# Will this change to a Trainium2 kernel pass its check?

The kernel runs 3 model parts in a row (gpt2xl, stablelm, starcoder3) on the 8 cores of one Trainium2 chip. It is written with Tile and Bass and kept as a source tree under src/, which a build step joins into one file. The check builds it, runs it in the instruction-level simulator with the race detector on, and compares the outputs with a reference. The source before the change passes.

## The change

~~~diff
--- a/src/common/gemm.py
+++ b/src/common/gemm.py
@@ -1,25 +1,44 @@
+from concourse import mybir
 def chain(m, s, out, bank, pairs, *ready):
     m.pe.wait(*ready, *bank.freed)
     n = len(pairs)
     for k, (lhsT, rhs) in enumerate(pairs):
         inst = m.nc.tensor.matmul(out, lhsT, rhs, start=k == 0, stop=k == n - 1)
     mark = m.pe.tick(inst)
+    _listed(m, s, [bank], pairs)
+    return mark
+def _listed(m, s, banks, pairs):
     seen = set()
-    for t in (bank.f32, *(t for pair in pairs for t in pair)):
+    for t in (*(bank.f32 for bank in banks), *(t for pair in pairs for t in pair)):
         if t.tensor.name not in seen:
             seen.add(t.tensor.name)
             s.last(m.pe, t)
-    return mark
 def twins(m, s, rows, cols, bank, pairs, *ready):
     parts = [bank.f32[a:a + rows, 0:cols] for a in (0, 64)]
     m.pe.wait(*ready, *bank.freed)
     n = len(pairs)
     for k, (lhsT, rhs) in enumerate(pairs):
         inst = m.nc.tensor.matmul(parts[k % 2], lhsT, rhs, start=k < 2, stop=k >= n - 2, tile_position=(0, 64 * (k % 2)))
-    mark, seen = m.pe.tick(inst), set()
-    for t in (bank.f32, *(t for pair in pairs for t in pair)):
-        if t.tensor.name not in seen:
-            seen.add(t.tensor.name)
-            s.last(m.pe, t)
+    mark = m.pe.tick(inst)
+    _listed(m, s, [bank], pairs)
     return parts, mark
+def beside(m, s, rows, cols, banks, chains, *ready):
+    outs = [bank.f32[a:a + rows, 0:cols] for bank, a in zip(banks, (0, 64))]
+    m.pe.wait(*ready, *banks[0].freed, *banks[1].freed)
+    n = len(chains[0])
+    for k in range(n):
+        for g in range(2):
+            lhsT, rhs = chains[g][k]
+            inst = m.nc.tensor.matmul(outs[g][:, 0:rhs.shape[-1]], lhsT, rhs, start=k == 0, stop=k == n - 1, tile_position=(0, 64 * g))
+    mark = m.pe.tick(inst)
+    _listed(m, s, banks, [*chains[0], *chains[1]])
+    return outs, mark
+def summed(m, s, out, low, high, tmp, mark, bank):
+    m.act.wait(mark)
+    a = m.act.tick(m.nc.scalar.copy(tmp, low))
+    m.dve.wait(a)
+    d = m.dve.tick(m.nc.vector.tensor_tensor(out, tmp, high, mybir.AluOpType.add))
+    bank.freed = (a, d)
+    s.last(m.act, tmp, bank.f32)
+    s.last(m.dve, out, tmp, bank.f32)
 
--- a/src/gpt2xl/finish.py
+++ b/src/gpt2xl/finish.py
@@ -5,15 +5,17 @@
 ALU = mybir.AluOpType
 def run(m, s, blocks, banks, chunks, after=None):
     lo, n = 16 * c.place(blocks[0]), 16 * len(blocks)
-    for i, (a, size) in enumerate(chunks):
-        bank = banks[i % len(banks)]
-        ps = bank.f32[lo:lo + n, 0:size]
-        pairs = [(rows_of(m, 16 * j, n), m.recv[b][:, a:a + size]) for j, b in enumerate(blocks)]
-        m.dve.wait(gemm.chain(m, s, ps, bank, pairs))
-        mark = m.dve.tick(m.nc.vector.tensor_tensor(m.y0[lo:lo + n, a:a + size], ps, m.xres[lo:lo + n, a:a + size], ALU.add))
-        bank.freed = (mark,)
-        s.last(m.dve, bank.f32, m.xres, m.y0)
-        if after:
-            mark = after(i, a, size, mark)
+    for i in range(0, len(chunks), 2):
+        pair, use = chunks[i:i + 2], [banks[(i + g) % len(banks)] for g in range(2)]
+        chains = [[(rows_of(m, 16 * j, n), m.recv[b][:, a:a + size]) for j, b in enumerate(blocks)] for a, size in pair]
+        outs, read = gemm.beside(m, s, n, 512, use, chains)
+        for g, (a, size) in enumerate(pair):
+            m.dve.wait(read)
+            out, x = m.y0[lo:lo + n, a:a + size], m.xres[lo:lo + n, a:a + size]
+            mark = m.dve.tick(m.nc.vector.tensor_tensor(out, x, outs[g][:, 0:size], ALU.add))
+            use[g].freed = (mark,)
+            s.last(m.dve, use[g].f32, m.xres, m.y0)
+            if after:
+                mark = after(i + g, a, size, mark)
     return mark
 
--- a/src/schedule.py
+++ b/src/schedule.py
@@ -103,32 +103,29 @@
         with section(m, f"down2_{n}") as s:
             if not n:
                 weights(m, s, [(m.wo3, "starcoder3_w_o")])
-            down2.chunk(m, s, 0, n, m.bank[n])
+            down2.chunk(m, s, n, m.bank[n])
         if n % 2:
             enter3.gather_parts(m, x, n // 2)
     down2.scatter(m, x, 0)
-    with section(m, "rows3") as s:
+    with section(m, "down2_4") as s:
         m.act.tick(m.nc.scalar.activation(m.warm, m.minus_half, mybir.ActivationFunctionType.Exp))
         s.last(m.act, m.warm, m.minus_half)
-        for n in range(4):
-            down2.chunk(m, s, 1, n, m.bank[4 + n])
-        warm.keep(m, s, m.bank[3], 12)
-        mark = enter3.rows(m, s, m.bank[0:4])
-        ready = enter3.centre(m, s, mark)
+        for n in range(2):
+            down2.short_chunks(m, s, n, m.bank[4 + 2 * n:6 + 2 * n])
+    down2.scatter(m, x, 1)
+def starcoder3(m, x):
+    stablelm_down(m, x)
+    with section(m, "project3") as s:
+        warm.keep(m, s, m.bank[7], 8)
+        ready = enter3.centre(m, s, enter3.rows(m, s, m.bank[0:4]))
         warm.keep(m, s, m.bank[7], 6)
-    return ready
-def starcoder3(m, x):
-    ready = stablelm_down(m, x)
-    down2.scatter(m, x, 1)
-    with section(m, "project3") as s:
         h3 = enter3.turn(m, s, ready, m.bank[0])
         warm.keep(m, s, m.bank[7], 5)
         project3.run(m, s, h3, m.bank[1])
-        output3.residual(m, s)
     project3.scatter(m, x)
     with section(m, "finish2") as s:
-        for n in range(4):
-            down2.finish(m, s, n, m.bank[2 + n])
+        for n in range(2):
+            down2.finish(m, s, n, m.bank[2 + 2 * n:4 + 2 * n])
         warm.keep(m, s, m.bank[7], 6)
     down2.send(m, x)
     with section(m, "scores3") as s:
--- a/src/stablelm/down.py
+++ b/src/stablelm/down.py
@@ -4,12 +4,18 @@
 from src.stablelm import config as c
 ALU = mybir.AluOpType
 OWN = slice(64, 96)
-def chunk(m, s, j, n, bank):
-    a, rows = 512 * n, 64 if j else 128
-    ps = bank.f32[0:rows, :]
-    pairs = [(m.hid2[0:c.frows(f), f, 128 * j:128 * j + rows], m.wd2[0:c.frows(f), f, a:a + 512]) for f in range(c.FT)]
-    out = m.part2[2][0:rows, a:a + 512] if j else m.part2[n // 2][:, a % 1024:a % 1024 + 512]
-    flip.copied(m, s, (m.dve, m.act)[n % 2], out, ps, gemm.chain(m, s, ps, bank, pairs), bank)
+def chunk(m, s, n, bank):
+    a = 512 * n
+    ps = bank.f32[:, 0:512]
+    pairs = [(m.hid2[0:c.frows(f), f, 0:128], m.wd2[0:c.frows(f), f, a:a + 512]) for f in range(c.FT)]
+    mark = gemm.chain(m, s, ps, bank, pairs)
+    flip.copied(m, s, (m.dve, m.act)[n % 2], m.part2[n // 2][:, a % 1024:a % 1024 + 512], ps, mark, bank)
+def short_chunks(m, s, n, banks):
+    cols = [slice(1024 * n + 512 * g, 1024 * n + 512 * g + 512) for g in range(2)]
+    chains = [[(m.hid2[0:c.frows(f), f, 128:192], m.wd2[0:c.frows(f), f, cols[g]]) for f in range(c.FT)] for g in range(2)]
+    outs, mark = gemm.beside(m, s, 64, 512, banks, chains)
+    for g, line in enumerate((m.dve, m.act)):
+        flip.copied(m, s, line, m.part2[2][0:64, cols[g]], outs[g], mark, banks[g])
 def pad(m, s):
     m.pool.settle()
     m.pool.tick(m.nc.gpsimd.memset(m.part2[2][64:128, :], 0.0))
@@ -18,18 +24,23 @@
     for n in range(2) if not j else (2,):
         out = m.recv2[0][:, 1024 * n:1024 * n + 1024] if not j else m.recv2[1]
         x.scatter(out, m.part2[n], "R (S a) n -> S (R a) n")
-def finish(m, s, n, bank):
-    nc, a, y, one = m.nc, 512 * n, m.y0[OWN, :], m.ident[OWN, OWN]
-    ps, cut = bank.f32[OWN, :], min(512, c.DIN - 512 * n)
-    m.pe.wait(*bank.freed)
-    for j in range(2):
-        nc.tensor.matmul(ps, rows_of(m, 16 * j, 32), m.recv2[j][:, a:a + 512], start=not j, stop=False)
-    if cut < 512:
-        nc.tensor.matmul(ps[:, cut:512], one, y[:, 0:512 - cut], start=False, stop=False)
-    m.act.wait(m.pe.tick(nc.tensor.matmul(ps[:, 0:cut], one, y[:, a:a + cut], start=False, stop=True)))
-    bank.freed = (m.act.tick(nc.scalar.copy(m.y1[OWN, a:a + 512], ps)),)
-    s.last(m.pe, bank.f32, m.pick, m.ident, m.y0, *m.recv2)
-    s.last(m.act, bank.f32, m.y1)
+def finish(m, s, n, banks):
+    y, one = m.y0[OWN, :], m.ident[OWN, OWN]
+    outs = [bank.f32[a:a + 32, :] for bank, a in zip(banks, (0, 64))]
+    m.pe.wait(*banks[0].freed, *banks[1].freed)
+    for g in range(2):
+        a, at = 1024 * n + 512 * g, (0, 64 * g)
+        for j in range(2):
+            m.nc.tensor.matmul(outs[g], rows_of(m, 16 * j, 32), m.recv2[j][:, a:a + 512], start=not j, stop=False, tile_position=at)
+        cut = min(512, c.DIN - a)
+        at = (64, 64 * g)
+        if cut < 512:
+            m.nc.tensor.matmul(outs[g][:, cut:512], one, y[:, 0:512 - cut], start=False, stop=False, tile_position=at)
+        inst = m.nc.tensor.matmul(outs[g][:, 0:cut], one, y[:, a:a + cut], start=False, stop=True, tile_position=at)
+        m.act.wait(m.pe.tick(inst))
+        banks[g].freed = (m.act.tick(m.nc.scalar.copy(m.y1[OWN, a:a + 512], outs[g])),)
+    s.last(m.pe, m.pick, m.ident, m.y0, *m.recv2, *(b.f32 for b in banks))
+    s.last(m.act, m.y1, *(b.f32 for b in banks))
 def send(m, x):
     x.gather(m.y1all, m.y1[OWN, :], "R (j a) n -> S (j R a) n", j=2)
 def store(m):
--- a/src/starcoder3/enter.py
+++ b/src/starcoder3/enter.py
@@ -10,22 +10,25 @@
     x.gather(m.y0odd, m.y0[65:80:2, :], "R p n -> S (R p) n")
 def rows(m, s, banks):
     nc, one, odd = m.nc, m.ident[0:24, 0:24], m.y0odd[0:24, :]
-    for n, bank in enumerate(banks):
-        a = 512 * n
-        ps, cut = bank.f32[0:24, :], min(512, 1600 - a)
-        m.pe.wait(*bank.freed)
-        half = slice(a % 1024, a % 1024 + 512)
-        nc.tensor.matmul(ps, rows_of(m, 0, 24), m.p16[n // 2][:, half], start=True, stop=False)
-        nc.tensor.matmul(ps, m.pick8, m.p8[n // 2][:, half], start=False, stop=False)
-        if cut < 512:
-            nc.tensor.matmul(ps[:, cut:512], one, odd[:, 0:512 - cut], start=False, stop=False)
-        m.act.wait(m.pe.tick(nc.tensor.matmul(ps[:, 0:cut], one, odd[:, a:a + cut], start=False, stop=True)))
-        s.last(m.pe, bank.f32, m.pick, m.pick8, m.p16[n // 2], m.p8[n // 2], m.y0odd, m.ident)
-        mark = m.act.tick(nc.scalar.copy(m.x3[:, a:a + 512], ps))
-        bank.freed = (mark,)
-        s.last(m.act, bank.f32, m.x3)
-        m.dve.wait(mark)
-        mark = m.dve.tick(nc.vector.bn_stats(m.st3[:, n, :], m.x3[:, a:a + 512]))
+    for n in range(2):
+        outs = [bank.f32[a:a + 24, :] for bank, a in zip(banks[2 * n:2 * n + 2], (0, 64))]
+        m.pe.wait(*banks[2 * n].freed, *banks[2 * n + 1].freed)
+        for k, (lhsT, t) in enumerate(((rows_of(m, 0, 24), m.p16[n]), (m.pick8, m.p8[n]))):
+            for g in range(2):
+                nc.tensor.matmul(outs[g], lhsT, t[:, 512 * g:512 * g + 512], start=not k, stop=False, tile_position=(0, 64 * g))
+        for g in range(2):
+            a = 1024 * n + 512 * g
+            cut, at = min(512, 1600 - a), (0, 64 * g)
+            if cut < 512:
+                nc.tensor.matmul(outs[g][:, cut:512], one, odd[:, 0:512 - cut], start=False, stop=False, tile_position=at)
+            inst = nc.tensor.matmul(outs[g][:, 0:cut], one, odd[:, a:a + cut], start=False, stop=True, tile_position=at)
+            m.act.wait(m.pe.tick(inst))
+            mark = m.act.tick(nc.scalar.copy(m.x3[:, a:a + 512], outs[g]))
+            banks[2 * n + g].freed = (mark,)
+            m.dve.wait(mark)
+            mark = m.dve.tick(nc.vector.bn_stats(m.st3[:, 2 * n + g, :], m.x3[:, a:a + 512]))
+        s.last(m.pe, m.pick, m.pick8, m.p16[n], m.p8[n], m.y0odd, m.ident, *(b.f32 for b in banks[2 * n:2 * n + 2]))
+        s.last(m.act, m.x3, *(b.f32 for b in banks[2 * n:2 * n + 2]))
     s.last(m.dve, m.x3, m.st3)
     return mark
 def centre(m, s, mark):
--- a/src/starcoder3/output.py
+++ b/src/starcoder3/output.py
@@ -1,23 +1,16 @@
-from concourse import mybir
 from src.common import gemm
 from src.starcoder3 import config as c
-ALU = mybir.AluOpType
 def run(m, s, bank):
     v, marks = m.nc.vector, []
     for g in range(2):
         src = m.mixall.rearrange("p c (g t x) -> p g x c t", g=2, t=3)[:, g]
         marks.append(m.dve.tick(v.tensor_copy(m.mixc[:, 12 * g:12 * g + 12, :].rearrange("p x (c t) -> p x c t", c=8), src)))
     s.last(m.dve, m.mixall, m.mixc)
-    (low, high), mark = gemm.twins(m, s, 24, 384, bank, [(m.mixc[:, h, :], m.wo3[:, h, :]) for h in range(24)], *marks)
-    m.dve.wait(mark)
-    m.dve.wait(m.dve.tick(v.tensor_tensor(m.y3f, low, m.x3b, ALU.add)))
-    mark = m.dve.tick(v.tensor_tensor(m.y3, high, m.y3f, ALU.add))
-    bank.freed = (mark,)
-    s.last(m.dve, m.y3, m.y3f, m.x3b, bank.f32)
+    one = m.ident[0:24, 0:24]
+    pairs = [(one, m.x3own), (one, m.bo3w)] + [(m.mixc[:, h, :], m.wo3[:, h, :]) for h in range(24)]
+    (low, high), mark = gemm.twins(m, s, 24, 384, bank, pairs, *marks)
+    gemm.summed(m, s, m.y3, low, high, m.y3low, mark, bank)
     return marks[0]
-def residual(m, s):
-    m.pool.tick(m.nc.gpsimd.tensor_tensor(m.x3b, m.x3own, m.bo3w, ALU.add))
-    s.last(m.pool, m.x3b, m.x3own, m.bo3w)
 def send(m, x):
     x.gather(m.y2, m.y3, "R t n -> S t R n")
     m.nc.sync.dma_start(m.outs[2], m.y2.rearrange("t r n -> t (r n)"))
--- a/src/starcoder3/plan.py
+++ b/src/starcoder3/plan.py
@@ -15,8 +15,8 @@
     m.xhat3 = p("xhat3", "D", 14336, [24, 2048])
     m.y3 = p("y3", "D", 0, [24, 384])
     m.x3own = p("x3own", "D", 1024, [24, 384])
-    m.x3b = p("x3b", "H", 0, [24, 384], F32)
-    m.y3f = p("y3f", "H", 1536, [24, 384], F32)
+    m.q3low = p("q3low", "H", 0, [24, 448], F32)
+    m.y3low = p("y3low", "H", 1792, [24, 384], F32)
     m.mixc = p("mixc", "D", 18432, [128, 24, 24])
     m.h3T = p("h3T", "G", 8192, [128, c.KT, 24])
     m.q3 = p("q3", "B", 0, [24, 448], F32)
--- a/src/starcoder3/project.py
+++ b/src/starcoder3/project.py
@@ -1,14 +1,9 @@
-from concourse import mybir
 from src.common import gemm
 from src.starcoder3 import config as c
-ALU = mybir.AluOpType
 def run(m, s, ready, bank):
-    (low, high), mark = gemm.twins(m, s, 24, 448, bank, [(m.h3T[:, k, :], m.w3[:, k, :]) for k in range(c.KT)], ready)
-    m.dve.wait(mark)
-    m.dve.wait(m.dve.tick(m.nc.vector.tensor_tensor(m.q3, low, m.b3w, ALU.add)))
-    mark = m.dve.tick(m.nc.vector.tensor_tensor(m.q3, high, m.q3, ALU.add))
-    bank.freed = (mark,)
-    s.last(m.dve, m.q3, m.b3w, bank.f32)
+    pairs = [(m.h3T[:, k, :], m.w3[:, k, :]) for k in range(c.KT)] + [(m.ident[0:24, 0:24], m.b3w)]
+    (low, high), mark = gemm.twins(m, s, 24, 448, bank, pairs, ready)
+    gemm.summed(m, s, m.q3, low, high, m.q3low, mark, bank)
 def scatter(m, x):
     x.scatter(m.q72, m.q3[:, 0:384].rearrange("t (h e) -> t h e", h=3), "R (S t) h e -> S (R t h) e")
     x.scatter(m.kn, m.q3[:, 384:416], "R (S t) n -> S t (R n)")
~~~

## Review

The diff moves the calls enter3.rows and enter3.centre from the section rows3 of stablelm_down into project3, after down2.scatter of part 1, renames what is left of rows3 to down2_4, and deletes output3.residual. This read of src/schedule.py around that hunk asks which sections, scatters and weight loads stand before and after the moved work, and which banks each of them is handed.

~~~text
$ cat -n src/schedule.py | sed -n '66,145p'
66	        down.run(m, s, b, banks)
67	    exchanges.scatter_part(m, x, b)
68	def gpt2xl_down(m, x):
69	    low, high = m.bank[0:4], m.bank[4:8]
70	    for b in range(3):
71	        block(m, x, b, (high, low)[b % 2])
72	    centred = {}
73	    def sums(s):
74	        mark = finish.run(m, s, (0, 1), low, c2.STATS, enter2.statistics(m, s))
75	        centred[0] = enter2.centre(m, s, mark)
76	    block(m, x, 3, low, sums)
77	    with section(m, "turn2") as s:
78	        enter2.turn(m, s, centred[0], m.bank[0])
79	    enter2.gather(m, x)
80	    enter3.gather_residual(m, x)
81	    exchanges.send_y0(m, x, 0)
82	    block(m, x, 4, high)
83	    exchanges.store_y0(m, 0)
84	    block(m, x, 5, low)
85	def stablelm_up(m, x):
86	    with section(m, "hidden_a") as s:
87	        for f in range(3):
88	            hidden2.run(m, s, f, m.bank[4 + 2 * (f % 2):6 + 2 * (f % 2)])
89	    with section(m, "finish_b") as s:
90	        finish.run(m, s, (2, 3, 4, 5), m.bank[0:4], c1.CHUNKS)
91	    exchanges.send_y0(m, x, 1)
92	    with section(m, "hidden_b") as s:
93	        names = ((m.w3[:, :, 0:384], "w_q"), (m.w3[:, :, 384:416], "w_k"), (m.w3[:, :, 416:448], "w_v"))
94	        weights(m, s, [(t, "starcoder3_" + name) for t, name in names])
95	        wide = lambda name: m.ins["starcoder3_" + name][None, :].partition_broadcast(24)
96	        m.stream.load(s, m.b3w, [(m.b3w[:, a:a + n], wide(name)) for a, name, n in ((0, "b_q", 384), (384, "b_k", 32), (416, "b_v", 32))])
97	        m.stream.load(s, m.bo3w, [(m.bo3w, wide("b_o"))])
98	        for f in range(3, c2.FT):
99	            hidden2.run(m, s, f, m.bank[4 + 2 * (f % 2):6 + 2 * (f % 2)])
100	        down2.pad(m, s)
101	def stablelm_down(m, x):
102	    for n in range(4):
103	        with section(m, f"down2_{n}") as s:
104	            if not n:
105	                weights(m, s, [(m.wo3, "starcoder3_w_o")])
106	            down2.chunk(m, s, 0, n, m.bank[n])
107	        if n % 2:
108	            enter3.gather_parts(m, x, n // 2)
109	    down2.scatter(m, x, 0)
110	    with section(m, "rows3") as s:
111	        m.act.tick(m.nc.scalar.activation(m.warm, m.minus_half, mybir.ActivationFunctionType.Exp))
112	        s.last(m.act, m.warm, m.minus_half)
113	        for n in range(4):
114	            down2.chunk(m, s, 1, n, m.bank[4 + n])
115	        warm.keep(m, s, m.bank[3], 12)
116	        mark = enter3.rows(m, s, m.bank[0:4])
117	        ready = enter3.centre(m, s, mark)
118	        warm.keep(m, s, m.bank[7], 6)
119	    return ready
120	def starcoder3(m, x):
121	    ready = stablelm_down(m, x)
122	    down2.scatter(m, x, 1)
123	    with section(m, "project3") as s:
124	        h3 = enter3.turn(m, s, ready, m.bank[0])
125	        warm.keep(m, s, m.bank[7], 5)
126	        project3.run(m, s, h3, m.bank[1])
127	        output3.residual(m, s)
128	    project3.scatter(m, x)
129	    with section(m, "finish2") as s:
130	        for n in range(4):
131	            down2.finish(m, s, n, m.bank[2 + n])
132	        warm.keep(m, s, m.bank[7], 6)
133	    down2.send(m, x)
134	    with section(m, "scores3") as s:
135	        past, new = m.bank[1:3], m.bank[3]
136	        turned = rotary3.key(m, s)
137	        views, marks = scores3.past_scores(m, s, rotary3.query(m, s, m.bank[0]), past)
138	        new_mark = scores3.new_scores(m, s, rotary3.key_columns(m, s, m.bank[4], turned), new)
139	        m.sp.wait(new_mark)
140	        warm.keep(m, s, m.bank[7], 2)
141	    exchanges.store_y0(m, 1)
142	    with section(m, "values3") as s:
143	        mark = scores3.minus_max(m, s, views, marks, new_mark, new, past, m.bank[0])
144	        warm.keep(m, s, m.bank[7], 2)
145	        marks = scores3.exponentials(m, s, views, mark, new, past)
~~~

src/schedule.py shows finish.run at lines 74 and 90, output3.residual at 127, and the loads of b3w and bo3w at 96 to 97. The diff replaces x3b and y3f with q3low and y3low in pool H; this read of src/starcoder3/plan.py asks for the dtypes of b3w, bo3w and x3own and the offsets of these tiles.

~~~text
$ cat -n src/starcoder3/plan.py | sed -n '1,60p'
1	from src.common.arena import F32
2	from src.starcoder3 import config as c
3	def place(m):
4	    p = m.arena.place
5	    m.KT3 = p("KT3", "A", 24576, [128, c.PAIRS, c.NJ, 128])
6	    m.Kn = p("Kn", "E", 0, [128, c.PAIRS, c.NJ, 128])
7	    m.V3 = p("V3", "E", 0, [128, c.PAIRS, c.NJ, 128])
8	    m.y0odd = p("y0odd", "B", 16896, [64, 1600])
9	    m.w3 = p("w3", "B", 20800, [128, c.KT, 448])
10	    m.wo3 = p("wo3", "C", 0, [128, c.KT, 384])
11	    m.p16 = [p(f"p16{n}", "D", 2048 * n, [128, 1024]) for n in range(2)]
12	    m.p8 = [p(f"p8{n}", "D", 4096 + 2048 * n, [64, 1024]) for n in range(2)]
13	    m.y2 = p("y2", "E", 0, [24, 8, 384])
14	    m.x3 = p("x3", "D", 8192, [24, c.D])
15	    m.xhat3 = p("xhat3", "D", 14336, [24, 2048])
16	    m.y3 = p("y3", "D", 0, [24, 384])
17	    m.x3own = p("x3own", "D", 1024, [24, 384])
18	    m.x3b = p("x3b", "H", 0, [24, 384], F32)
19	    m.y3f = p("y3f", "H", 1536, [24, 384], F32)
20	    m.mixc = p("mixc", "D", 18432, [128, 24, 24])
21	    m.h3T = p("h3T", "G", 8192, [128, c.KT, 24])
22	    m.q3 = p("q3", "B", 0, [24, 448], F32)
23	    m.q72 = p("q72", "B", 1792, [72, 128], F32)
24	    m.kn = p("kn", "B", 2304, [3, 256], F32)
25	    m.vn = p("vn", "B", 3328, [3, 256], F32)
26	    m.vnb = p("vnb", "B", 4352, [3, 256])
27	    m.turn = [p(f"turn{i}", "B", 4864 + 512 * i, [72, 128], F32) for i in range(2)]
28	    m.turn += [p(f"turn{i}", "D", i * 1024, [3, 256], F32) for i in (2, 3)]
29	    m.qr = p("qr", "B", 5888, [72, 128])
30	    m.kr = p("kr", "B", 6144, [3, 256])
31	    m.qT3 = p("qT3", "B", 6656, [128, 72])
32	    m.kT3 = p("kT3", "B", 6816, [128, 2, 3])
33	    m.mx3 = [p(f"mx3{i}", "B", 6848 + 160 * i, [128, 72]) for i in range(3)]
34	    m.snb = p("snb", "B", 7328, [3, 72])
35	    m.diag = p("diag", "B", 7488, [72, 72])
36	    m.neg72 = p("neg72", "B", 7648, [72, 1], F32)
37	    m.bo3w = p("bo3w", "B", 7680, [24, 384])
38	    m.P3 = p("P3", "G", 0, [128, c.NJ, c.NS])
39	    m.pnew = p("pnew", "G", 1600, [3, 72])
40	    m.mixT3 = p("mixT3", "G", 1792, [128, 72])
41	    m.rs = p("rs", "G", 1984, [128, 72], F32)
42	    m.mixall = p("mixall", "G", 2304, [128, 8, 72])
43	    m.b3w = p("b3w", "F", 17792, [24, 448])
44	    m.gained3 = p("gained3", "D", 4096, [128, c.KT, 24], F32)
45	    m.mv3 = p("mv3", "K", 2272, [24, 4], F32)
46	    m.cosb = p("cosb", "K", 3040, [72, 64])
47	    m.sinb = p("sinb", "K", 3168, [72, 64])
48	    m.ss = p("ss", "K", 3296, [72, 2, 64], F32)
49	    m.st3 = p("st3", "K", 1952, [24, 6, 6], F32)
50	    m.pick8 = p("pick8", "K", 3808, [64, 24])
51	    m.mask3 = p("mask3", "K", 3872, [3, 2, 3, 12])
~~~

The plan shows b3w, bo3w and x3own with no dtype argument, x3own at D 1024 inside p16[0], and x3b and y3f at H 0 and H 1536; the diff puts q3low and y3low at H 0 and H 1792 instead. This grep over src asks which other tiles stand in pools H and D, and at which bytes.

~~~text
$ grep -rnE '"[HDK]",|"H"|psum|PSUM|bank = |\.bank\b = ' src
src/main.py:22:    m.bank = m.arena.bank
src/starcoder3/plan.py:11:    m.p16 = [p(f"p16{n}", "D", 2048 * n, [128, 1024]) for n in range(2)]
src/starcoder3/plan.py:12:    m.p8 = [p(f"p8{n}", "D", 4096 + 2048 * n, [64, 1024]) for n in range(2)]
src/starcoder3/plan.py:14:    m.x3 = p("x3", "D", 8192, [24, c.D])
src/starcoder3/plan.py:15:    m.xhat3 = p("xhat3", "D", 14336, [24, 2048])
src/starcoder3/plan.py:16:    m.y3 = p("y3", "D", 0, [24, 384])
src/starcoder3/plan.py:17:    m.x3own = p("x3own", "D", 1024, [24, 384])
src/starcoder3/plan.py:18:    m.x3b = p("x3b", "H", 0, [24, 384], F32)
src/starcoder3/plan.py:19:    m.y3f = p("y3f", "H", 1536, [24, 384], F32)
src/starcoder3/plan.py:20:    m.mixc = p("mixc", "D", 18432, [128, 24, 24])
src/starcoder3/plan.py:28:    m.turn += [p(f"turn{i}", "D", i * 1024, [3, 256], F32) for i in (2, 3)]
src/starcoder3/plan.py:44:    m.gained3 = p("gained3", "D", 4096, [128, c.KT, 24], F32)
src/starcoder3/plan.py:45:    m.mv3 = p("mv3", "K", 2272, [24, 4], F32)
src/starcoder3/plan.py:46:    m.cosb = p("cosb", "K", 3040, [72, 64])
src/starcoder3/plan.py:47:    m.sinb = p("sinb", "K", 3168, [72, 64])
src/starcoder3/plan.py:48:    m.ss = p("ss", "K", 3296, [72, 2, 64], F32)
src/starcoder3/plan.py:49:    m.st3 = p("st3", "K", 1952, [24, 6, 6], F32)
src/starcoder3/plan.py:50:    m.pick8 = p("pick8", "K", 3808, [64, 24])
src/starcoder3/plan.py:51:    m.mask3 = p("mask3", "K", 3872, [3, 2, 3, 12])
src/common/arena.py:18:        self.f32 = nc.alloc_psum_tensor(f"bank{n}", [P, 512], F32)[:]
src/common/arena.py:26:        self.bank = [Bank(nc, n) for n in range(8)]
src/common/tables.py:4:    m.ident = p("ident", "K", 0, [128, 128])
src/common/tables.py:5:    m.mask_qk = p("mask_qk", "K", 256, [128, 128])
src/common/tables.py:6:    m.mask_kq = p("mask_kq", "K", 512, [128, 128])
src/common/tables.py:7:    m.ones = p("ones", "K", 768, [128, 128])
src/common/tables.py:8:    m.cols1 = p("cols1", "K", 1024, [128, 64], F32)
src/common/tables.py:9:    m.cols2 = p("cols2", "K", 1280, [128, 80], F32)
src/common/tables.py:10:    m.pick = p("pick", "K", 4032, [128, 112])
src/common/tables.py:11:    m.minus_half = p("minus_half", "K", 1792, [128, 1], F32)
src/common/tables.py:12:    m.zeros = p("zeros", "K", 1600, [128, 64])
src/common/tables.py:13:    m.warm = p("warm", "K", 1728, [128, 1], F32)
src/common/tables.py:14:    m.stage2 = p("stage2", "H", 768, [80, 128])
src/gpt2xl/project.py:25:        bank = banks[n]
src/gpt2xl/plan.py:5:    m.hT = [p(f"hT{h}", "D", h * 9984, [128, c.KT, c.HALF]) for h in range(2)]
src/gpt2xl/plan.py:6:    m.h2T = [p(f"h2T{h}", "D", h * 9984, [128, 8, c.KT, 48]) for h in range(2)]
src/gpt2xl/plan.py:7:    m.recv = [p(f"recv{b}", "D", b * 3200, [128, c.D]) for b in range(c.BLOCKS)]
src/gpt2xl/plan.py:24:    m.xres = p("xres", "H", 0, [96, c.D], F32)
src/gpt2xl/plan.py:30:    m.xown = p("xown", "D", 0, [96, c.D])
src/gpt2xl/plan.py:31:    m.rowb = p("rowb", "D", 3200, [96, c.D])
src/gpt2xl/plan.py:33:    m.stage1 = p("stage1", "H", 0, [26, 128])
(54 lines in all)
~~~

Pool H holds q3low at 0 and y3low at 1792, stage1 at 0, stage2 at 768 and xres at 0 with 96 rows of c.D F32, so q3low overlaps xres, which finish.run reads. This read of src/common/arena.py, which places them, asks what guards the handover between overlapping tiles and how large H is.

~~~text
$ cat -n src/common/arena.py | sed -n '1,60p'
1	from concourse import mybir
2	BF16, F32 = mybir.dt.bfloat16, mybir.dt.float32
3	P = 128
4	SLAB = 212_800
5	ZONE = dict(
6	    A=0,
7	    B=41_600,
8	    C=84_800,
9	    D=129_856,
10	    E=149_824,
11	    F=166_720,
12	    G=186_688,
13	    H=202_112,
14	    K=208_512,
15	)
16	class Bank:
17	    def __init__(self, nc, n):
18	        self.f32 = nc.alloc_psum_tensor(f"bank{n}", [P, 512], F32)[:]
19	        self.bf16 = self.f32.bitcast(BF16)
20	        self.freed = ()
21	class Arena:
22	    def __init__(self, nc):
23	        self.nc = nc
24	        self.base = (nc.sbuf_base + 31) // 32 * 32
25	        self.slab = nc.alloc_sbuf_tensor("slab", [P, SLAB], mybir.dt.uint8)
26	        self.bank = [Bank(nc, n) for n in range(8)]
27	        self.whole = {b.f32.tensor.name: b.f32 for b in self.bank}
28	    def place(self, name, zone, at, shape, dtype=BF16):
29	        size = 4 if dtype == F32 else 2
30	        for n in shape[1:]:
31	            size *= n
32	        start = ZONE[zone] + at
33	        assert start % 32 == 0 and start + size <= SLAB, (name, start, size)
34	        t = self.nc.alloc_sbuf_tensor_at(name, list(shape), dtype, offset=self.base + start)[:]
35	        self.whole[t.tensor.name] = t
36	        return t
~~~

The H bytes of q3low overlap xres, project3.run needs b3w, and output3.run now needs x3own and bo3w. This grep over src asks, among other names, where section, last, tick, wait and settle are defined and where xres, x3own, p8, y0odd, STATS and CHUNKS are set or used.

~~~text
$ grep -rnE 'STATS|CHUNKS|m\.xres|x3own|def (section|last|tick|wait|settle|copied|rows_of|statistics|place|keep)\b|m\.p8|y0odd|m\.pick\b|part2 =|p\("(part2|hid2|y0|recv2|y1)' src
src/starcoder3/output.py:19:    m.pool.tick(m.nc.gpsimd.tensor_tensor(m.x3b, m.x3own, m.bo3w, ALU.add))
src/starcoder3/output.py:20:    s.last(m.pool, m.x3b, m.x3own, m.bo3w)
src/starcoder3/plan.py:3:def place(m):
src/starcoder3/plan.py:8:    m.y0odd = p("y0odd", "B", 16896, [64, 1600])
src/starcoder3/plan.py:12:    m.p8 = [p(f"p8{n}", "D", 4096 + 2048 * n, [64, 1024]) for n in range(2)]
src/starcoder3/plan.py:17:    m.x3own = p("x3own", "D", 1024, [24, 384])
src/starcoder3/enter.py:8:    x.gather(m.p8[n], m.part2[n][33:49:2, :], "R p n -> S (R p) n")
src/starcoder3/enter.py:10:    x.gather(m.y0odd, m.y0[65:80:2, :], "R p n -> S (R p) n")
src/starcoder3/enter.py:12:    nc, one, odd = m.nc, m.ident[0:24, 0:24], m.y0odd[0:24, :]
src/starcoder3/enter.py:19:        nc.tensor.matmul(ps, m.pick8, m.p8[n // 2][:, half], start=False, stop=False)
src/starcoder3/enter.py:23:        s.last(m.pe, bank.f32, m.pick, m.pick8, m.p16[n // 2], m.p8[n // 2], m.y0odd, m.ident)
src/starcoder3/enter.py:38:    m.stream.load(s, m.x3own, [(m.x3own, m.x3[:, bass.ds(m.pid * 384, 384)])], whole, reads=(m.x3,))
src/schedule.py:74:        mark = finish.run(m, s, (0, 1), low, c2.STATS, enter2.statistics(m, s))
src/schedule.py:90:        finish.run(m, s, (2, 3, 4, 5), m.bank[0:4], c1.CHUNKS)
src/schedule.py:171:    phase(m, 11, [*m.recv, m.h1T, m.y0odd, *m.y0all], gpt2xl_down, stablelm_up)
src/schedule.py:172:    phase(m, 13, [*m.p16, *m.p8, *m.recv2, m.q72, m.kn, m.vn, m.mixall, m.y1all, m.y2], starcoder3)
src/common/flip.py:37:def copied(m, s, line, dst, ps, mark, bank, *free):
src/common/warm.py:1:def keep(m, s, bank, n, *ready):
src/common/arena.py:28:    def place(self, name, zone, at, shape, dtype=BF16):
src/common/lines.py:6:    def tick(self, inst):
src/common/lines.py:10:    def wait(self, *marks):
src/common/lines.py:18:    def settle(self):
src/common/lines.py:23:    def last(self, line, *tensors):
src/common/lines.py:35:def section(m, name):
src/common/tables.py:2:def place(m):
src/common/tables.py:10:    m.pick = p("pick", "K", 4032, [128, 112])
src/common/consts.py:39:    nc.vector.memset(m.pick, 0.0)
src/common/consts.py:40:    nc.vector.tensor_reduce(m.pick[:, 48:64], stage.rearrange("p r a -> p a r"), mybir.AxisListType.X, ALU.max)
src/common/consts.py:41:def rows_of(m, first, n):
src/common/consts.py:42:    return m.pick[:, 48 - first:48 - first + n]
src/build.py:181:    def place(name):
src/gpt2xl/norm1.py:3:def statistics(m, s, b, loaded, mv_free):
src/gpt2xl/norm1.py:5:    return norm.scales(m, s, mv, c.EPS, norm.stats(m, s, m.xt[b], c.CHUNKS, m.st[b % 2], mv, (loaded, mv_free)), bias=False)[0]
src/gpt2xl/down.py:5:    for n, (a, size) in enumerate(c.CHUNKS):
src/gpt2xl/down.py:10:    for n, (a, size) in enumerate(c.CHUNKS):
src/gpt2xl/down.py:16:    for n, (a, size) in enumerate(c.CHUNKS):
src/gpt2xl/config.py:8:CHUNKS = [(n * 400, 400) for n in range(4)]
src/gpt2xl/config.py:9:OCHUNKS = [(0, 448), (448, 448), (896, 448), (1344, 256)]
src/gpt2xl/config.py:11:def place(b):
src/gpt2xl/norm2.py:11:    ready = [norm.centred(m, s, line, m.xhat2[:, a:b], m.xres[:, a:b], mv, one)
(61 lines in all)
~~~

src/common/arena.py lines 5 to 15 and 28 to 36 put H at 202112 up to K at 208512, so y3low ends inside H, and placement itself orders nothing. The other grep pointed to src/common/lines.py for tick, wait, last and section; this read asks what each orders at a section's start and end.

~~~text
$ cat -n src/common/lines.py | sed -n '1,80p'
1	from contextlib import contextmanager
2	class Line:
3	    def __init__(self, m, name, engine, step=1):
4	        self.name, self.e, self.sem, self.step = name, engine, m.tc.alloc_semaphore("line_" + name), step
5	        self.n, self.seen, self.part = 0, {}, None
6	    def tick(self, inst):
7	        inst.then_inc(self.sem, self.step)
8	        self.n += self.step
9	        return self, self.n, self.part
10	    def wait(self, *marks):
11	        for mark in marks:
12	            if mark is None or mark[2] != self.part or self.seen.get(mark[0].name, 0) >= mark[1]:
13	                continue
14	            self.seen[mark[0].name] = mark[1]
15	            self.e.wait_ge(mark[0].sem, mark[1])
16	    def mark(self):
17	        return self, self.n, self.part
18	    def settle(self):
19	        self.wait(self.mark())
20	class Section:
21	    def __init__(self, m, serial):
22	        self.m, self.ends, self.serial = m, {}, serial
23	    def last(self, line, *tensors):
24	        for t in tensors:
25	            name = t.tensor.name
26	            self.ends.setdefault(name, [self.m.arena.whole[name], {}])[1][line.name] = (line, line.n)
27	    def fill(self, done):
28	        for t, by in self.ends.values():
29	            for line, n in by.values():
30	                done.setdefault((line.sem, n), []).append(t)
31	        for line in self.m.lines:
32	            if line.n:
33	                done.setdefault((line.sem, line.n), [])
34	@contextmanager
35	def section(m, name):
36	    done, s = {}, Section(m, m.sections)
37	    m.sections += 1
38	    for line in m.lines:
39	        line.n, line.seen, line.part = 0, {}, s.serial
40	    with m.tc.tile_critical(name=name, done=done):
41	        yield s
42	        s.fill(done)
43	def make(m):
44	    nc = m.nc
45	    m.sections = 0
46	    m.pe, m.act, m.dve, m.pool, m.sp = (
47	        Line(m, n, e) for n, e in (("pe", nc.tensor), ("act", nc.scalar), ("dve", nc.vector), ("pool", nc.gpsimd), ("sp", nc.sync)))
48	    m.lines = [m.pe, m.act, m.dve, m.pool, m.sp]
~~~

src/common/lines.py shows that wait skips marks of another section (line 12) and that section zeroes every count (39). Hazard one: rows and turn now share section project3 and bank 0, so the bank 0 reuse needs a wait. Do centre and turn in src/starcoder3/enter.py, a hunk's file, wait for bank.freed, and what orders the load of x3own over p16[0]?

~~~text
$ cat -n src/starcoder3/enter.py | sed -n '1,60p'
1	from concourse import bass, mybir
2	from src.common import norm
3	from src.common.consts import rows_of
4	from src.starcoder3 import config as c
5	ALU = mybir.AluOpType
6	def gather_parts(m, x, n):
7	    x.gather(m.p16[n], m.part2[n][1:33:2, :], "R p n -> S (R p) n")
8	    x.gather(m.p8[n], m.part2[n][33:49:2, :], "R p n -> S (R p) n")
9	def gather_residual(m, x):
10	    x.gather(m.y0odd, m.y0[65:80:2, :], "R p n -> S (R p) n")
11	def rows(m, s, banks):
12	    nc, one, odd = m.nc, m.ident[0:24, 0:24], m.y0odd[0:24, :]
13	    for n, bank in enumerate(banks):
14	        a = 512 * n
15	        ps, cut = bank.f32[0:24, :], min(512, 1600 - a)
16	        m.pe.wait(*bank.freed)
17	        half = slice(a % 1024, a % 1024 + 512)
18	        nc.tensor.matmul(ps, rows_of(m, 0, 24), m.p16[n // 2][:, half], start=True, stop=False)
19	        nc.tensor.matmul(ps, m.pick8, m.p8[n // 2][:, half], start=False, stop=False)
20	        if cut < 512:
21	            nc.tensor.matmul(ps[:, cut:512], one, odd[:, 0:512 - cut], start=False, stop=False)
22	        m.act.wait(m.pe.tick(nc.tensor.matmul(ps[:, 0:cut], one, odd[:, a:a + cut], start=False, stop=True)))
23	        s.last(m.pe, bank.f32, m.pick, m.pick8, m.p16[n // 2], m.p8[n // 2], m.y0odd, m.ident)
24	        mark = m.act.tick(nc.scalar.copy(m.x3[:, a:a + 512], ps))
25	        bank.freed = (mark,)
26	        s.last(m.act, bank.f32, m.x3)
27	        m.dve.wait(mark)
28	        mark = m.dve.tick(nc.vector.bn_stats(m.st3[:, n, :], m.x3[:, a:a + 512]))
29	    s.last(m.dve, m.x3, m.st3)
30	    return mark
31	def centre(m, s, mark):
32	    root, mark = norm.scales(m, s, m.mv3, c.EPS, norm.aggregate(m, s, m.st3, m.mv3, 4, mark, again=2))
33	    ready = [norm.centred(m, s, line, m.xhat3[:, a:b], m.x3[:, a:b], m.mv3, one)
34	             for line, a, b, one in ((m.dve, 0, 1408, root), (m.act, 1408, 2048, mark))]
35	    m.pool.wait(*ready)
36	    whole = m.pool.tick(m.nc.gpsimd.tensor_copy(m.x3[:, 2048:3072], m.x3[:, 0:1024]))
37	    s.last(m.pool, m.x3)
38	    m.stream.load(s, m.x3own, [(m.x3own, m.x3[:, bass.ds(m.pid * 384, 384)])], whole, reads=(m.x3,))
39	    return ready
40	def turn(m, s, ready, bank):
41	    nc = m.nc
42	    ps = bank.bf16[:, 0:384].rearrange("p (k t) -> p k t", k=16)
43	    m.pe.wait(*ready, *bank.freed)
44	    for k in range(16):
45	        inst = nc.tensor.transpose(ps[:, k, :], m.xhat3[:, 128 * k:128 * k + 128], m.ident[0:24, 0:24])
46	    m.dve.wait(m.pe.tick(inst))
47	    s.last(m.pe, m.xhat3, m.ident, bank.f32)
48	    marks = []
49	    for k, n in ((0, 16), (16, 8)):
50	        gain = m.cols2[:, 32 + k:32 + k + n].unsqueeze(2).to_broadcast([128, n, 24])
51	        marks.append(m.dve.tick(nc.vector.tensor_tensor(m.gained3[:, k:k + n, :], ps[:, 0:n, :], gain, ALU.mult)))
52	    bank.freed = (marks[-1],)
53	    m.dve.wait(marks[-1])
54	    bias = m.cols2[:, 56:80].unsqueeze(2).to_broadcast([128, 24, 24])
55	    mark = m.dve.tick(nc.vector.tensor_tensor(m.h3T, m.gained3, bias, ALU.add))
56	    s.last(m.dve, bank.f32, m.gained3, m.h3T, m.cols2)
57	    return mark
~~~

src/starcoder3/enter.py line 43 waits for bank.freed, so bank 0 is ordered; the x3own load waits on whole, which follows ready, hence rows. Hazard two: scatter 1 now stands before rows, so recv2[1] may overwrite y0odd, p16 or p8. This read of src/stablelm/plan.py asks where recv2, part2, hid2 and y1all lie.

~~~text
$ cat -n src/stablelm/plan.py | sed -n '1,50p'
1	from src.common.arena import F32
2	from src.stablelm import config as c
3	def place(m):
4	    p = m.arena.place
5	    m.wg = p("wg", "C", 0, [128, c.KT, 640])
6	    m.wu = p("wu", "C", 20480, [128, c.KT, 640])
7	    m.wgu = p("wgu", "C", 40960, [128, c.KT, 128])
8	    m.wd2 = p("wd2", "A", 0, [128, c.FT, c.D])
9	    m.xhatl = p("xhatl", "F", 2048, [96, c.D])
10	    m.h1own = [p(f"h1own{j}", "G", 13952 + 512 * j, [128, c.KT, 16]) for j in range(2)]
11	    m.h1T = p("h1T", "B", 0, [128, 16, 256])
12	    m.gained = p("gained", "F", 0, [128, 2, 256], F32)
13	    m.part2 = [p(f"part2{n}", "B", 8448 + 2048 * n, [128, 1024]) for n in range(2)] + [p("part22", "B", 12544, [128, c.D])]
14	    m.hid2 = p("hid2", "G", 0, [128, c.FT, c.T])
15	    m.silu = [p(f"silu{i}", "G", 2304 + 768 * i, [128, c.T], F32) for i in range(2)]
16	    m.recv2 = [p(f"recv2{j}", "F", 9600 + 4096 * j, [128, c.D]) for j in range(2)]
17	    m.y1 = p("y1own", "G", 4096, [96, c.D])
18	    m.st2 = p("st2", "K", 1824, [96, 5, 6], F32)
19	    m.mv2 = p("mv2", "K", 2272, [96, 4], F32)
~~~

src/stablelm/plan.py puts recv2[1] at F 13696 and part22 at B 12544, while y0odd is at B 16896 and p16 and p8 are in D, so the earlier scatter overwrites none of them. Hazard three: beside indexes chains[1], so an odd number of STATS chunks would break finish.run. This grep over src/stablelm asks what STATS, statistics, FT and frows are.

~~~text
$ grep -rnE 'STATS|def |^[A-Z]+ ?=|st2|bn_stats|return|m\.y0\b' src/stablelm
src/stablelm/down.py:5:ALU = mybir.AluOpType
src/stablelm/down.py:6:OWN = slice(64, 96)
src/stablelm/down.py:7:def chunk(m, s, j, n, bank):
src/stablelm/down.py:13:def pad(m, s):
src/stablelm/down.py:17:def scatter(m, x, j):
src/stablelm/down.py:21:def finish(m, s, n, bank):
src/stablelm/down.py:22:    nc, a, y, one = m.nc, 512 * n, m.y0[OWN, :], m.ident[OWN, OWN]
src/stablelm/down.py:31:    s.last(m.pe, bank.f32, m.pick, m.ident, m.y0, *m.recv2)
src/stablelm/down.py:33:def send(m, x):
src/stablelm/down.py:35:def store(m):
src/stablelm/config.py:2:KT = 16
src/stablelm/config.py:3:FF = 704
src/stablelm/config.py:4:FT = 6
src/stablelm/config.py:5:EPS = 1e-6
src/stablelm/config.py:6:CHUNKS = [(n * 512, 512) for n in range(4)]
src/stablelm/config.py:7:STATS = [(0, 448), (448, 384), (832, 384), (1216, 384)]
src/stablelm/config.py:8:def frows(f):
src/stablelm/config.py:9:    return min(128, FF - 128 * f)
src/stablelm/plan.py:3:def place(m):
src/stablelm/plan.py:18:    m.st2 = p("st2", "K", 1824, [96, 5, 6], F32)
src/stablelm/enter.py:4:ALU = mybir.AluOpType
src/stablelm/enter.py:5:OWN = slice(64, 96)
src/stablelm/enter.py:6:def statistics(m, s):
src/stablelm/enter.py:7:    def after(n, a, size, mark):
src/stablelm/enter.py:9:        mark = m.dve.tick(m.nc.vector.bn_stats(m.st2[OWN, n, :], m.y0[OWN, a:a + size]))
src/stablelm/enter.py:10:        s.last(m.dve, m.st2, m.y0)
src/stablelm/enter.py:11:        return mark
src/stablelm/enter.py:12:    return after
src/stablelm/enter.py:13:def centre(m, s, mark):
src/stablelm/enter.py:14:    st, mv, out, y = m.st2[OWN, :, :], m.mv2[OWN, :], m.xhatl[OWN, :], m.y0[OWN, :]
src/stablelm/enter.py:16:    return (norm.centred(m, s, m.dve, out[:, 0:1600], y, mv, root),
src/stablelm/enter.py:18:def turn(m, s, ready, bank):
src/stablelm/enter.py:37:def gather(m, x):
src/stablelm/hidden.py:5:ACT = mybir.ActivationFunctionType
src/stablelm/hidden.py:6:ALU = mybir.AluOpType
src/stablelm/hidden.py:7:def weights(m, s):
src/stablelm/hidden.py:12:def run(m, s, f, banks):
src/stablelm/hidden.py:27:    return out[-1][1]
~~~

STATS at src/stablelm/config.py line 7 and CHUNKS at src/gpt2xl/config.py line 8 both hold four chunks, so each pair is full and no index is missing. Hazard four: beside, rows and finish pass tile_position with 128, 64, 32 and 24 contraction rows. This grep over lib/concourse asks what matmul demands of tile_position.

~~~text
$ grep -rnE 'tile_position|tile_size' lib/concourse
(library or docs, not printed)
~~~

Those lines of lib/concourse showed no rule for matmul's tile_position; hazard four stays open. Hazard five: x3own and bo3w now stay live until output3.run, past down2.send, whose y1all no printed line places, and the grep for pool tiles ended in src/gpt2xl/plan.py. Do xres, y0 or another tile in this file share bytes with x3own, bo3w, b3w, q3low or y3low?

~~~text
$ cat -n src/gpt2xl/plan.py | sed -n '1,50p'
1	from src.common.arena import F32
2	from src.gpt2xl import config as c
3	def place(m):
4	    p = m.arena.place
5	    m.hT = [p(f"hT{h}", "D", h * 9984, [128, c.KT, c.HALF]) for h in range(2)]
6	    m.h2T = [p(f"h2T{h}", "D", h * 9984, [128, 8, c.KT, 48]) for h in range(2)]
7	    m.recv = [p(f"recv{b}", "D", b * 3200, [128, c.D]) for b in range(c.BLOCKS)]
8	    m.wq, m.wk, m.wv = (p(f"w{n}", "E", 6656 * i, [128, c.KT, 256]) for i, n in enumerate("qkv"))
9	    m.xt = [p(f"xt{b}", "A", 3200 * b, [128, c.D]) for b in range(c.BLOCKS)]
10	    m.xhat = [p(f"centred{i}", "F", 3072 + 3200 * i, [128, c.D]) for i in range(3)]
11	    m.PT = [p(f"PT{i}", "F", 7680 + 4608 * i, [128, 6, c.HALF]) for i in range(2)]
12	    m.mix = [p(f"mix{h}", "F", 16896 + 1536 * h, [128, 3, 256]) for h in range(2)]
13	    m.mixown = p("mixown", "F", 0, [96, 8, 192])
14	    m.mix24 = p("mix24", "F", 3072, [96, 8, 64])
15	    m.mixT = p("mixT", "F", 4096, [128, c.KT, 96])
16	    m.xhat2 = p("xhat2", "F", 7680, [96, c.D])
17	    m.h2own = p("h2own", "F", 10880, [128, 2, c.KT, 48])
18	    m.part = [p(f"part{b}", "F", 3200 * b, [128, c.D]) for b in range(c.BLOCKS)]
19	    m.QT = [p(f"QT{h}", "G", 3072 * h, [128, c.SLOTS, c.HALF]) for h in range(2)]
20	    m.KTr = [p(f"KTr{h}", "G", 6144 + 3072 * h, [128, c.SLOTS, c.HALF]) for h in range(2)]
21	    m.V = p("V", "G", 12288, [128, c.BLOCKS, c.SLOTS, 65])
22	    m.hid = [p(f"hid{h}", "G", 5376 * h, [128, c.FT, c.HALF]) for h in range(2)]
23	    m.y0 = p("y0own", "G", 10752, [96, c.D])
24	    m.xres = p("xres", "H", 0, [96, c.D], F32)
25	    m.wo = p("wo", "A", 0, [128, c.KT, c.D])
26	    m.wup = p("wup", "B", 0, [128, c.KT, c.FF])
27	    m.wdn = p("wdn", "B", 20800, [128, 6, c.D])
28	    m.wdn6 = p("wdn6", "B", 40000, [128, 400])
29	    m.wup6 = p("wup6", "F", 13408, [128, c.KT, 128])
30	    m.xown = p("xown", "D", 0, [96, c.D])
31	    m.rowb = p("rowb", "D", 3200, [96, c.D])
32	    m.rowd = p("rowd", "G", 10752, [96, c.D])
33	    m.stage1 = p("stage1", "H", 0, [26, 128])
34	    m.stage1b = p("stage1b", "H", 256, [4, 128])
35	    m.stage1c = p("stage1c", "H", 512, [33, 128])
36	    m.st = [p(f"st{i}", "K", at, [128, 4, 6], F32) for i, at in enumerate((2304, 2112))]
37	    m.mv = [p(f"mv{i}", "K", at, [128, 4], F32) for i, at in enumerate((2400, 2208))]
38	    m.mx = [p(f"mx{i}", "K", at, [128, 3, 2], F32) for i, at in enumerate((1760, 1824))]
39	    m.negm = p("negm", "K", 2432, [128, c.SLOTS, c.BLOCKS])
40	    m.rinv = [p(f"rinv{i}", "K", at, [128, 3], F32) for i, at in enumerate((2496, 2240))]
41	    m.bv = p("bv", "K", 2528, [128, 256])
~~~

The plan puts xres in H 0 to 6400, y0own in G at 10752 and xown in D; it does not place y1all, so that part stays open. For hazard four, beside ticks its last matmul alone, and STATS pairs a 448-column chain with a 384-column one. Does docs say whether matmuls at different tile_position complete in order and which positions are legal?

~~~text
$ grep -rnE 'tile_position|[Cc]olumn (group|tile)|[Rr]ow group|PE.*(in order|in-order|out of order)|(in order|in-order|out of order).*(PE|matmul|engine)' docs
(library or docs, not printed)
~~~

By line 431 of 01-tensor-engine.md in docs, the start partitions of the operands (0, 32, 64 or 96) fix the tile: those of lhsT and rhs in SBUF give its row, that of the output slice in PSUM gives its column; matmul raises if an explicit tile_position differs from this. The new calls keep to that. Completion order across groups was not settled here, so that part of hazard four stays open. y1all's place also stays open. Does the changed kernel build, run without a race and match the reference?

## Verdict

1. The change pairs matmul chains over two banks at partitions 0 and 64, moves rows into project3 after scatter 1, and adds biases as matmuls.
2. Bank 0: rows and turn share a section; starcoder3/enter.py:43 waits for bank.freed, and the new rows sets it. gained3 (D 4096) overlaps p8[0], but enter.py:46 puts DVE behind PE's transposes, which follow rows.
3. Earlier scatter 1: recv2[1] is at F 13696 (stablelm/plan.py:16); y0odd is in B, p16 and p8 in D (starcoder3/plan.py:8-12), so no overlap. b3w begins at F 17792, and 9600+4096+4096 equals 17792 if the row holds 2048 columns.
4. H: q3low and y3low overlap xres (gpt2xl/plan.py:24). finish_b reads xres before project3 (schedule.py:89-90), and finish.run still lists it in s.last. In H, q3low ends at 448x4=1792, where y3low starts.
5. Pairs: STATS and CHUNKS have four entries each; no index is missing.
6. x3own and bo3w live longer; the printed plans put no later tile on them, though y1all's place was not read: open, likely harmless.
7. Positions equal operand starts: (0,0), (0,64), (64,0), (64,64).
8. Weightiest: beside ticks the last matmul alone, with 448 against 384 columns. Completion order across groups is open; in-order completion is likely. Outcome: likely passes.

Forecast: passes.

## The check

~~~text
tile_stack_gpt2xl_stablelm_starcoder3.py: 43 modules, 1516 lines
Relative error of output 0 in the simulator: 3.959e-03
Relative error of output 1 in the simulator: 5.572e-03
Relative error of output 2 in the simulator: 6.179e-03
1 passed
~~~

## What the pass rests on

The check passed with output errors 3.959e-03, 5.572e-03 and 6.179e-03, so the sole tick in beside did not break the race detector's order; completion order across groups is not shown by those lines. Before that tick is taken from the second chain, does the library source say how RaceCondition is decided, by order or by simulated time?

~~~text
$ grep -rnE 'RaceCondition|race_detect|happens.before|vector.clock|RaceDetector' lib/concourse
(library or docs, not printed)
~~~

The grep points to lib/concourse/race_detector.pyi, whose class names include RaceCondition and PsumBankConflict; those lines did not show whether order or simulated time decides a race. This patch moves the one tick of beside to the last matmul of chain 0. Does the read of the second bank then lose its order with the last matmul of chain 1?

In beside the tick stands on the last matmul issued, that of chain 1, so one wait by the reader covers both banks. With the tick on the last matmul of chain 0, the final matmul of chain 1 comes after the increment and no wait covers it. In finish.run the DVE addition then reads outs[1] after the same mark, and no semaphore orders it behind that matmul. The kernel should fail with a race on PSUM between a matmul write and a read of the second bank.

~~~diff
--- a/src/common/gemm.py
+++ b/src/common/gemm.py
@@ -29,7 +29,8 @@
     for k in range(n):
         for g in range(2):
             lhsT, rhs = chains[g][k]
-            inst = m.nc.tensor.matmul(outs[g][:, 0:rhs.shape[-1]], lhsT, rhs, start=k == 0, stop=k == n - 1, tile_position=(0, 64 * g))
+            step = m.nc.tensor.matmul(outs[g][:, 0:rhs.shape[-1]], lhsT, rhs, start=k == 0, stop=k == n - 1, tile_position=(0, 64 * g))
+            inst = inst if g else step
     mark = m.pe.tick(inst)
     _listed(m, s, banks, [*chains[0], *chains[1]])
     return outs, mark
~~~

A data race: the detector should raise RaceCondition on bank1 in PSUM, between the last matmul of chain 1 in beside and the DVE addition in src/gpt2xl/finish.py; the build itself likely succeeds.

~~~text
tile_stack_gpt2xl_stablelm_starcoder3.py: 43 modules, 1517 lines
E   concourse.bass_interp.WorkerRaceCondition: Worker process crashed during simulation: 1 (exit code 1), 2 (exit code 1), 3 (exit code 1), 4 (exit code 1), 5 (exit code 1), 6 (exit code 1), 7 (exit code 1), 8 (exit code 1)
E   Worker 1 raised bass_rust.PsumBankConflict: PSUM bank conflict (core 0): DVE READ(bank1) and the earlier PE WRITE(bank1) both use PSUM bank 1, partitions 64-95, and nothing orders them: the earlier instruction is PE instruction #911 and engine DVE is only synchronized with PE instructions through #910. Two engines may not access one 2048-byte PSUM bank within the same 32-partition quadrant at the same time, reads included and whether or not their bytes overlap (here partitions 64-95 on PE and 64-95 on DVE): the bank is one single-ported RAM per partition and the hardware does not arbitrate. On trn2 the NEFF runs to completion and NRT reports TRAINIUM_NC_ERROR_TYPE_PSUM_COLLISION (NRT_EXEC_COMPLETED_WITH_ERR, code 1004), a colliding read can return corrupted data and a colliding Activation or DVE write is mostly dropped; measured for every pairing of a PE write, an Activation read or write and a DVE read or write in one block, clean across quadrants and across banks. Order the two with a semaphore wait, or put them on different banks. (neuron-cc's scheduler fences such pairs, in a
E   Prior Instruction I-2201 :  PE Matmult out=[dt.float32@bank1_set+32768:[[512, 32], [1, 384]]] in=[dt.bfloat16@timed_kernel/recv1_110_set+448:[[1600, 128], [1, 384]], dt.bfloat16@timed_kernel/pick_100_set+32:[[112, 128], [1, 32]]] start_tensor_calc=False stop_tensor_calc=True tile_size=(128, 32) tile_position=(0, 64)  layer=timed_kernel
E   Current Instruction I-2206 : DVE TensorTensor wait:S[DMAHOSTGEN1_88]>=48 out=[dt.bfloat16@timed_kernel/y0own_149_set+102848:[[1600, 32], [1, 384]]] in=[dt.float32@timed_kernel/xres_150_set+102848:[[1600, 32], [1, 384]], dt.float32@bank1_set+32768:[[512, 32], [1, 384]]] op=AluOpType.add  update:S[line_dve]++1 layer=timed_kernel
E   Prior WRITE AP: PhysicalAccessPattern(ap=[[512, 32], [1, 384]], offset=32768, dtype=dt.float32, dynamic_ap_info=None, memref='bank1', memsetref='bank1_set', shape_register=None, bass_ap=None)
E   Current READ AP: PhysicalAccessPattern(ap=[[512, 32], [1, 384]], offset=32768, dtype=dt.float32, dynamic_ap_info=None, memref='bank1', memsetref='bank1_set', shape_register=None, bass_ap=None)
E   Prior Instruction Traceback:
E     File "test_sim_stack_gpt2xl_stablelm_starcoder3.py", line 1161, in test_tile_stack_gpt2xl_stablelm_starcoder3
E       _rtest()
E     File "test_sim_stack_gpt2xl_stablelm_starcoder3.py", line 867, in test_tile_stack_gpt2xl_stablelm_starcoder3
E       _ret = tile_stack_gpt2xl_stablelm_starcoder3_kernel(tc, ins, outs)
E     File "src/main.py:30, in tile_stack_gpt2xl_stablelm_starcoder3_kernel
E       schedule__run(m)
E     File "src/schedule.py:168, in schedule__run
E       schedule__phase(m, 11, [*m.recv, m.h1T, m.y0odd, *m.y0all], schedule__gpt2xl_down, schedule__stablelm_up)
E     File "src/schedule.py:155, in schedule__phase
E       stage(m, x)
E     File "src/schedule.py:76, in schedule__gpt2xl_down
E       schedule__block(m, x, 3, low, sums)
E     File "src/schedule.py:65, in schedule__block
E       before(s)
E     File "src/schedule.py:74, in sums
E       mark = gpt2xl_finish__run(m, s, (0, 1), low, stablelm_config__STATS, stablelm_enter__statistics(m, s))
E     File "src/gpt2xl/finish.py:11, in gpt2xl_finish__run
E       outs, read = common_gemm__beside(m, s, n, 512, use, chains)
E     File "src/common/gemm.py:32, in common_gemm__beside
E       step = m.nc.tensor.matmul(outs[g][:, 0:rhs.shape[-1]], lhsT, rhs, start=k == 0, stop=k == n - 1, tile_position=(0, 64 * g))
E   Current Instruction Traceback:
E     File "test_sim_stack_gpt2xl_stablelm_starcoder3.py", line 1161, in test_tile_stack_gpt2xl_stablelm_starcoder3
E       _rtest()
E     File "test_sim_stack_gpt2xl_stablelm_starcoder3.py", line 867, in test_tile_stack_gpt2xl_stablelm_starcoder3
E       _ret = tile_stack_gpt2xl_stablelm_starcoder3_kernel(tc, ins, outs)
E     File "src/main.py:30, in tile_stack_gpt2xl_stablelm_starcoder3_kernel
E       schedule__run(m)
E     File "src/schedule.py:168, in schedule__run
E       schedule__phase(m, 11, [*m.recv, m.h1T, m.y0odd, *m.y0all], schedule__gpt2xl_down, schedule__stablelm_up)
E     File "src/schedule.py:155, in schedule__phase
E       stage(m, x)
E     File "src/schedule.py:76, in schedule__gpt2xl_down
E       schedule__block(m, x, 3, low, sums)
...
E       mark = gpt2xl_finish__run(m, s, (0, 1), low, stablelm_config__STATS, stablelm_enter__statistics(m, s))
E     File "src/gpt2xl/finish.py:15, in gpt2xl_finish__run
E       mark = m.dve.tick(m.nc.vector.tensor_tensor(out, x, outs[g][:, 0:size], gpt2xl_finish__ALU.add))
E   (The other workers' errors are in this exception's `raised`, and on stderr.)
1 failed
~~~

## Why

In src/common/gemm.py, beside issues two chains into two banks and puts its single PE tick on the last matmul issued, that of chain 1. In src/gpt2xl/finish.py the DVE additions wait for that mark before reading either bank. The changed kernel passed. With the tick moved to the last matmul of chain 0, worker 1 raised PsumBankConflict on bank1: DVE was synchronized with PE through #910, and the unordered matmul was #911. The runs do not isolate the earlier scatter of part2[2], the H placement of q3low and y3low, or the bank 0 wait in turn.

In these runs, the DVE addition of finish.run held where the mark it waited for was ticked on or after the last matmul into its bank, and failed where that matmul followed the tick.

Read before the verdict: src/schedule.py:66-145, src/starcoder3/plan.py:1-60, src/common/arena.py:1-60, src/common/lines.py:1-80, src/starcoder3/enter.py:1-60, src/stablelm/plan.py:1-50, src/gpt2xl/plan.py:1-50.
